# Will this change to a Trainium2 kernel pass its check?

The kernel runs 3 model parts in a row (ditl, santa, persimmon) on the 8 cores of one Trainium2 chip. It is written with Tile and Bass and kept as a source tree under src/, which a build step joins into one file. The check builds it, runs it in the instruction-level simulator with the race detector on, and compares the outputs with a reference. The source before the change passes.

## The change

~~~diff
--- a/src/ditl/attention.py
+++ b/src/ditl/attention.py
@@ -9,13 +9,6 @@
     lo, free = 64 * h, 64 - 64 * h
     queries = m.q[:, h, g].rearrange("p r i -> p (r i)")
     keys = m.k[:, h].rearrange("p g r i -> p (g r i)")
-    def score(i):
-        def f(pair, b):
-            q = queries[:, i * 128 : (i + 1) * 128]
-            return nc.tensor.matmul(pair[:, b, :], q, keys[:, b * 512 : (b + 1) * 512], start=True, stop=True)
-        return f
-    def maxima(i):
-        return lambda pair: (pair.rearrange("p b f -> p (b f)"), m.mw[:, index, free + i : free + i + 1])
     def key(j):
         def f(bank):
             last = nc.tensor.matmul(bank, keys[:, j * 128 : (j + 1) * 128], queries, start=True, stop=True)
@@ -47,33 +40,47 @@
         nc.scalar.wait_ge(s.pe.sem, s.pe.up(last))
         s.act.up(nc.scalar.copy(mix[:], t))
         s.free(s.act, mix)
-    return Unit([score(i) for i in range(4)], [maxima(i) for i in range(4)], turn, shift, [key(j) for j in range(8)], weigh, norm, after if h else None)
-def half(env, m, s, g):
-    nc, read = env.nc, []
-    for p in range(2):
-        pair = env.arena.bank(2 * p, 2)
-        for b in range(2):
-            q = m.q[:, 0, 0].rearrange("p r i -> p (r i)")[:, (2 * p + b) * 128 : (2 * p + b + 1) * 128]
-            last = nc.tensor.matmul(pair[:, b, :], q, m.k[:, 0, g].rearrange("p r i -> p (r i)"), start=True, stop=True)
-        nc.vector.wait_ge(s.pe.sem, s.pe.up(last))
-        read.append(s.dve.up(nc.vector.tensor_reduce(out=m.mx[:, g, 2 * p : 2 * p + 2], in_=pair, axis=AX, op=MAX, negate=True)))
-    return read
+    return Unit(turn, shift, [key(j) for j in range(8)], weigh, norm, after if h else None)
+def maxima(env, m, s, g, step, b, i):
+    nc, pair = env.nc, env.arena.bank(2 * (step % 2), 2)
+    flat = lambda t, rows, h, part: t[rows, h, part].rearrange("p r i -> p (r i)")
+    for h in range(2):
+        rows = slice(64 * h, 64 * h + 64)
+        last = nc.tensor.matmul(pair[:, h, :], flat(m.q, rows, h, g)[:, i * 128 : (i + 1) * 128], flat(m.k, rows, h, b), start=True, stop=True)
+    nc.vector.wait_ge(s.pe.sem, s.pe.up(last))
+    return s.dve.up(nc.vector.tensor_reduce(out=m.mx[:, g, b, :, i], in_=pair, axis=AX, op=MAX, negate=True))
+def combine(env, m, s, g):
+    env.nc.vector.wait_ge(s.dve.sem, s.dve.n)
+    for h in range(2):
+        out = m.mw[:, 2 * g + h, 64 - 64 * h : 68 - 64 * h]
+        n = s.dve.up(env.nc.vector.tensor_tensor(out=out, in0=m.mx[:, g, 0, h], in1=m.mx[:, g, 1, h], op=MIN))
+    return n
+def first(env, m, s, b):
+    read = [0, 0]
+    if s.act.n:
+        env.nc.tensor.wait_ge(s.act.sem, s.act.n)
+    for i in range(4):
+        env.nc.tensor.wait_ge(s.dve.sem, read[i % 2])
+        read[i % 2] = maxima(env, m, s, 0, i, b, i)
+    s.free(s.pe, m.q, m.k, *env.arena.banks(0, 2))
+    s.free(s.dve, m.mx, *env.arena.banks(0, 2))
 def early(env, m):
     with section(env, "a_early", 1) as s:
-        half(env, m, s, 0)
-        s.free(s.pe, m.q, m.k, *env.arena.banks(0, 2))
-        s.free(s.dve, m.mx, *env.arena.banks(0, 2))
+        first(env, m, s, 0)
 def run(env, m):
     nc, c = env.nc, env.consts
-    def first(s):
-        read = half(env, m, s, 1)
+    def start(s):
         qkv.last(env, m, s)
-        nc.vector.wait_ge(s.dve.sem, read[1])
-        return read, s.dve.up(nc.vector.tensor_tensor(out=m.mw[:, 0, 64:68], in0=m.mx[:, 0], in1=m.mx[:, 1], op=MIN))
+        queries.append(s.act.n)
+        return combine(env, m, s, 0)
+    def scores(u):
+        nc.tensor.wait_ge(s.act.sem, queries[0])
+        return maxima(env, m, s, 1, u, u % 2, u // 2)
+    queries = []
     with section(env, "a_attention", 1) as s:
         p = Pipeline(env, s, cfg.SCALE)
         late = {(3, 2): lambda: mod.gate(env, m, s, 0, 2, nc.vector)}
-        p.run([unit(env, m, g, h) for g in range(2) for h in range(2)], first, late, lambda bank: warm.half(env, bank))
+        p.run([unit(env, m, g, h) for g in range(2) for h in range(2)], start, scores, lambda: combine(env, m, s, 1), late, lambda bank: warm.half(env, bank))
         s.free(s.pe, m.q, m.k, m.v, m.pt, m.mw, m.mixq, c.ident, c.ones, c.blocks, *env.arena.banks(0))
         s.free(s.dve, m.q, m.mw, m.mx, m.rec, m.mixq, c.blocks, *env.arena.banks(0, 2, 6, 7))
         s.free(s.act, m.pt, *env.arena.banks(4, 5), at=max(p.freed))
--- a/src/ditl/layer.py
+++ b/src/ditl/layer.py
@@ -48,7 +48,7 @@
     warm.up(env, 14, 5)
     qkv.first(env, m)
     attention.early(env, m)
-    qkv.second(env, m)
+    qkv.second(env, m, lambda s: attention.first(env, m, s, 1))
     env.stream.behind(m.xt)
     weights.mod(env, 1)
     weights.out(env)
--- a/src/ditl/pipeline.py
+++ b/src/ditl/pipeline.py
@@ -1,9 +1,9 @@
-from src.common.types import ACT, AX, BF16, MAX
+from src.common.types import ACT, BF16
 TURNED = slice(448, 512)
+SCORES = {(0, 0): 0, (0, 2): 1, (0, 4): 2, (0, 6): 3, (1, 0): 4, (1, 1): 5, (1, 3): 6, (1, 5): 7}
 class Unit:
-    def __init__(self, scores, maxima, turn, shift, keys, weigh, norm, after=None):
-        self.scores, self.maxima, self.turn, self.shift = scores, maxima, turn, shift
-        self.keys, self.weigh, self.norm, self.after = keys, weigh, norm, after
+    def __init__(self, turn, shift, keys, weigh, norm, after=None):
+        self.turn, self.shift, self.keys, self.weigh, self.norm, self.after = turn, shift, keys, weigh, norm, after
 class Pipeline:
     def __init__(self, env, s, scale):
         self.env, self.nc, self.s, self.scale = env, env.nc, s, scale
@@ -12,21 +12,9 @@
         self.late = None
     def out(self, k):
         return self.env.arena.bank(6 + k % 2)
-    def score(self, units, k, step):
-        if k >= len(units):
-            return
-        nc, s, unit, i = self.nc, self.s, units[k], step // 2
-        pair = self.env.arena.bank(2 * (i % 2), 2)
-        if step % 2 == 0:
-            nc.tensor.wait_ge(s.dve.sem, self.read[i % 2])
-        last = unit.scores[i](pair, step % 2)
-        if step % 2:
-            nc.vector.wait_ge(s.pe.sem, s.pe.up(last))
-            src, dst = unit.maxima[i](pair)
-            self.read[i % 2] = self.maxed = s.dve.up(nc.vector.tensor_reduce(out=dst, in_=src, axis=AX, op=MAX, negate=True))
     def turn(self, unit, k):
         nc, s, t = self.nc, self.s, self.out(k)[:, TURNED].bitcast(BF16)
-        nc.tensor.wait_ge(s.dve.sem, self.maxed)
+        nc.tensor.wait_ge(s.dve.sem, self.maxed[k // 2])
         nc.tensor.wait_ge(s.act.sem, self.copied)
         nc.vector.wait_ge(s.pe.sem, s.pe.up(unit.turn(t)))
         self.ready = s.dve.up(unit.shift(t))
@@ -38,12 +26,10 @@
             nc.vector.wait_ge(s.pe.sem, s.pe.up(last))
             unit.norm(s, self.out(k))
             self.late = (unit, self.out(k), s.dve.n) if unit.after else None
-    def run(self, units, first, steps, idle):
+    def run(self, units, start, scores, combine, steps, idle):
         nc, s = self.nc, self.s
-        self.read, self.maxed = first(s)
+        self.maxed = [start(s), None]
         self.turn(units[0], 0)
-        for step in range(2):
-            self.score(units, 1, step)
         before, normed = None, [0, 0]
         for k, unit in enumerate(units):
             if k:
@@ -62,14 +48,19 @@
                     nc.tensor.wait_ge(s.act.sem, self.copied)
                     idle(6 + (k + 1) % 2)
                     self.turn(units[k + 1], k + 1)
-                self.score(units, k + 1 + (j > 5), (j + 2) % 8)
+                if (k, j) in SCORES:
+                    step = SCORES[k, j]
+                    nc.tensor.wait_ge(s.dve.sem, self.read[step % 2])
+                    self.read[step % 2] = scores(step)
+                    if step == 7:
+                        self.maxed[1] = combine()
                 if before:
                     self.weigh(units, *before)
                     normed[before[0] % 2] = s.dve.n if before[1] == 7 else normed[before[0] % 2]
                 before = (k, j, self.freed[b])
                 if (k, j) in steps:
                     steps[k, j]()
-                elif k + 1 == len(units):
+                elif k > 1:
                     idle(0)
                 if j == 2 and self.late:
                     late, bank, count = self.late
--- a/src/ditl/plan.py
+++ b/src/ditl/plan.py
@@ -35,7 +35,7 @@
     "mw": ([128, 4, 128], BF16, A + 54 * KB + 256),
     "mixq": ([128, 8, 128], BF16, A + 55 * KB + 256),
     "rec": ([128, 4, 4], F32, A + 57 * KB + 256),
-    "mx": ([128, 2, 4], F32, A + 57 * KB + 320),
+    "mx": ([128, 2, 2, 2, 4], F32, A + 57 * KB + 320),
     "mix0": ([128, 512], BF16, A + 58 * KB),
     "mix1": ([128, 512], BF16, A + 59 * KB),
     **{f"mixes{g}": ([128, 8, 64], BF16, A + (60 + g) * KB) for g in range(2)},
--- a/src/ditl/qkv.py
+++ b/src/ditl/qkv.py
@@ -8,7 +8,6 @@
 def prepare(env, m):
     nc = env.nc
     for h, lo in ((0, 64), (1, 0)):
-        nc.vector.memset(m.q[lo : lo + 64, h], 0.0)
         nc.vector.memset(m.k[lo : lo + 64, h], 1.0)
     nc.vector.memset(m.mw[:], 0.0)
 def fold(env, m, which):
@@ -58,10 +57,12 @@
                 s.act.up(nc.scalar.activation(out, src, ACT.Identity, bias=bias))
         for up in {nc.vector: s.dve, nc.scalar: s.act}[engines[0]], {nc.vector: s.dve, nc.scalar: s.act}[engines[1]]:
             s.free(up, (m.q, m.k)[i], *self.env.arena.banks(b))
-    def values(self, b):
+    def values(self, b, between=None):
         nc, m, s, c, ps = self.nc, self.m, self.s, self.env.consts, self.env.arena.bank(b)
         nc.tensor.matmul(ps.rearrange("p (j f) -> p j f", j=4), c.ones[0:1, :], m.vrow[:].unsqueeze(1).broadcast_to([1, 4, 128]), start=True, stop=False, skip_group_check=True)
         for j in range(4):
+            if j == 2 and between:
+                between(s)
             for k in range(8):
                 for r in range(2):
                     last = nc.tensor.matmul(ps[64 * r : 64 * r + 64, 128 * j : 128 * j + 128], self.xs[:, 2 * j + r, k, :], m.wf[:, V, k, :], start=False, stop=k == 7, skip_group_check=True)
@@ -80,12 +81,12 @@
         half.turned(Q, 1, (nc.vector, nc.scalar))
         half.values(4)
         free(env, m, s, m.xs0, (0, 4))
-def second(env, m):
+def second(env, m, between):
     nc = env.nc
     with section(env, "a_qkv1", 0) as s:
         half = Half(env, m, s, 1)
-        half.turned(K, 5, (nc.vector, nc.scalar))
-        half.values(6)
+        half.turned(K, 5, (nc.scalar, nc.scalar))
+        half.values(6, between)
         free(env, m, s, m.xs1, (5, 6))
 def last(env, m, s):
     half = Half(env, m, s, 1)
~~~

## Review

The diff moves the score maxima of attention into qkv.second and the first pipeline units. What does src/ditl/attention.py hold before the change, and which waits guard the scores there?

~~~text
$ cat -n src/ditl/attention.py | sed -n '1,80p'
1	from src.ditl.pipeline import Pipeline, Unit
2	from src.common import warm
3	from src.common.section import section
4	from src.common.types import AX, BF16, MAX, MIN, MUL
5	from src.ditl import config as cfg
6	from src.ditl import mod, qkv
7	def unit(env, m, g, h):
8	    nc, c, index = env.nc, env.consts, 2 * g + h
9	    lo, free = 64 * h, 64 - 64 * h
10	    queries = m.q[:, h, g].rearrange("p r i -> p (r i)")
11	    keys = m.k[:, h].rearrange("p g r i -> p (g r i)")
12	    def score(i):
13	        def f(pair, b):
14	            q = queries[:, i * 128 : (i + 1) * 128]
15	            return nc.tensor.matmul(pair[:, b, :], q, keys[:, b * 512 : (b + 1) * 512], start=True, stop=True)
16	        return f
17	    def maxima(i):
18	        return lambda pair: (pair.rearrange("p b f -> p (b f)"), m.mw[:, index, free + i : free + i + 1])
19	    def key(j):
20	        def f(bank):
21	            last = nc.tensor.matmul(bank, keys[:, j * 128 : (j + 1) * 128], queries, start=True, stop=True)
22	            return last, bank, m.pt[:, index % 2, j, :]
23	        return f
24	    def turn(t):
25	        return nc.tensor.transpose(t, m.mw[:, index, :], c.ident[:])
26	    def shift(t):
27	        out = queries[free : free + 64].rearrange("p (b f) -> p b f", b=4)
28	        src = t[free : free + 64].unsqueeze(1).broadcast_to([64, 4, 128])
29	        return nc.vector.tensor_tensor(out=out, in0=src, in1=c.blocks[free : free + 64], op=MUL)
30	    def weigh(j, bank):
31	        for i in range(4):
32	            last = nc.tensor.matmul(bank[:, 65 * i : 65 * i + 65], m.pt[:, index % 2, j, i * 128 : (i + 1) * 128], m.v[:, j, h, :],
33	                                    start=j == 0 and i == 0, stop=j == 7, skip_group_check=True)
34	        return last
35	    def norm(s, bank):
36	        out = bank[:, 0:260].rearrange("p (t f) -> p t f", t=4)
37	        rec = m.rec[:, index, :]
38	        n = s.dve.up(nc.vector.reciprocal(rec, out[:, :, 64]))
39	        nc.vector.wait_ge(s.dve.sem, n)
40	        s.dve.up(nc.vector.tensor_tensor(out=m.mixq[:, 4 * g : 4 * g + 4, lo : lo + 64], in0=out[:, :, 0:64],
41	                                         in1=rec.unsqueeze(2).broadcast_to([128, 4, 64]), op=MUL))
42	    def after(s, bank, n):
43	        t, mix = bank.bitcast(BF16)[:, 0:512], (m.mix0, m.mix1)[g]
44	        nc.tensor.wait_ge(s.dve.sem, n)
45	        for i in range(4):
46	            last = nc.tensor.transpose(t[:, i * 128 : (i + 1) * 128], m.mixq[:, 4 * g + i, :], c.ident[:])
47	        nc.scalar.wait_ge(s.pe.sem, s.pe.up(last))
48	        s.act.up(nc.scalar.copy(mix[:], t))
49	        s.free(s.act, mix)
50	    return Unit([score(i) for i in range(4)], [maxima(i) for i in range(4)], turn, shift, [key(j) for j in range(8)], weigh, norm, after if h else None)
51	def half(env, m, s, g):
52	    nc, read = env.nc, []
53	    for p in range(2):
54	        pair = env.arena.bank(2 * p, 2)
55	        for b in range(2):
56	            q = m.q[:, 0, 0].rearrange("p r i -> p (r i)")[:, (2 * p + b) * 128 : (2 * p + b + 1) * 128]
57	            last = nc.tensor.matmul(pair[:, b, :], q, m.k[:, 0, g].rearrange("p r i -> p (r i)"), start=True, stop=True)
58	        nc.vector.wait_ge(s.pe.sem, s.pe.up(last))
59	        read.append(s.dve.up(nc.vector.tensor_reduce(out=m.mx[:, g, 2 * p : 2 * p + 2], in_=pair, axis=AX, op=MAX, negate=True)))
60	    return read
61	def early(env, m):
62	    with section(env, "a_early", 1) as s:
63	        half(env, m, s, 0)
64	        s.free(s.pe, m.q, m.k, *env.arena.banks(0, 2))
65	        s.free(s.dve, m.mx, *env.arena.banks(0, 2))
66	def run(env, m):
67	    nc, c = env.nc, env.consts
68	    def first(s):
69	        read = half(env, m, s, 1)
70	        qkv.last(env, m, s)
71	        nc.vector.wait_ge(s.dve.sem, read[1])
72	        return read, s.dve.up(nc.vector.tensor_tensor(out=m.mw[:, 0, 64:68], in0=m.mx[:, 0], in1=m.mx[:, 1], op=MIN))
73	    with section(env, "a_attention", 1) as s:
74	        p = Pipeline(env, s, cfg.SCALE)
75	        late = {(3, 2): lambda: mod.gate(env, m, s, 0, 2, nc.vector)}
76	        p.run([unit(env, m, g, h) for g in range(2) for h in range(2)], first, late, lambda bank: warm.half(env, bank))
77	        s.free(s.pe, m.q, m.k, m.v, m.pt, m.mw, m.mixq, c.ident, c.ones, c.blocks, *env.arena.banks(0))
78	        s.free(s.dve, m.q, m.mw, m.mx, m.rec, m.mixq, c.blocks, *env.arena.banks(0, 2, 6, 7))
79	        s.free(s.act, m.pt, *env.arena.banks(4, 5), at=max(p.freed))
80	        s.free(s.act, *env.arena.banks(6, 7))
~~~

The old score multiplied all 128 rows of m.q and m.k into a pair of banks, whose maxima went to m.mw; the diff multiplies the 64 rows of each head. Which values does Pipeline in src/ditl/pipeline.py give to read, copied and freed before its run, and in what order do its engines wait?

~~~text
$ cat -n src/ditl/pipeline.py | sed -n '1,80p'
1	from src.common.types import ACT, AX, BF16, MAX
2	TURNED = slice(448, 512)
3	class Unit:
4	    def __init__(self, scores, maxima, turn, shift, keys, weigh, norm, after=None):
5	        self.scores, self.maxima, self.turn, self.shift = scores, maxima, turn, shift
6	        self.keys, self.weigh, self.norm, self.after = keys, weigh, norm, after
7	class Pipeline:
8	    def __init__(self, env, s, scale):
9	        self.env, self.nc, self.s, self.scale = env, env.nc, s, scale
10	        self.read, self.freed = [0, 0], [0, 0]
11	        self.tiles = self.copied = 0
12	        self.late = None
13	    def out(self, k):
14	        return self.env.arena.bank(6 + k % 2)
15	    def score(self, units, k, step):
16	        if k >= len(units):
17	            return
18	        nc, s, unit, i = self.nc, self.s, units[k], step // 2
19	        pair = self.env.arena.bank(2 * (i % 2), 2)
20	        if step % 2 == 0:
21	            nc.tensor.wait_ge(s.dve.sem, self.read[i % 2])
22	        last = unit.scores[i](pair, step % 2)
23	        if step % 2:
24	            nc.vector.wait_ge(s.pe.sem, s.pe.up(last))
25	            src, dst = unit.maxima[i](pair)
26	            self.read[i % 2] = self.maxed = s.dve.up(nc.vector.tensor_reduce(out=dst, in_=src, axis=AX, op=MAX, negate=True))
27	    def turn(self, unit, k):
28	        nc, s, t = self.nc, self.s, self.out(k)[:, TURNED].bitcast(BF16)
29	        nc.tensor.wait_ge(s.dve.sem, self.maxed)
30	        nc.tensor.wait_ge(s.act.sem, self.copied)
31	        nc.vector.wait_ge(s.pe.sem, s.pe.up(unit.turn(t)))
32	        self.ready = s.dve.up(unit.shift(t))
33	    def weigh(self, units, k, j, n):
34	        nc, s, unit = self.nc, self.s, units[k]
35	        nc.tensor.wait_ge(s.act.sem, n)
36	        last = unit.weigh(j, self.out(k))
37	        if j == 7:
38	            nc.vector.wait_ge(s.pe.sem, s.pe.up(last))
39	            unit.norm(s, self.out(k))
40	            self.late = (unit, self.out(k), s.dve.n) if unit.after else None
41	    def run(self, units, first, steps, idle):
42	        nc, s = self.nc, self.s
43	        self.read, self.maxed = first(s)
44	        self.turn(units[0], 0)
45	        for step in range(2):
46	            self.score(units, 1, step)
47	        before, normed = None, [0, 0]
48	        for k, unit in enumerate(units):
49	            if k:
50	                nc.tensor.wait_ge(s.act.sem, self.freed[self.tiles % 2])
51	                idle(4 + self.tiles % 2)
52	            nc.tensor.wait_ge(s.dve.sem, self.ready)
53	            for j in range(8):
54	                b = self.tiles % 2
55	                self.tiles += 1
56	                nc.tensor.wait_ge(s.act.sem, self.freed[b])
57	                last, src, dst = unit.keys[j](self.env.arena.bank(4 + b))
58	                nc.scalar.wait_ge(s.pe.sem, s.pe.up(last))
59	                self.freed[b] = s.act.up(nc.scalar.activation(dst, src, ACT.Exp, scale=self.scale))
60	                if j == 7 and k + 1 < len(units):
61	                    nc.tensor.wait_ge(s.dve.sem, normed[(k + 1) % 2])
62	                    nc.tensor.wait_ge(s.act.sem, self.copied)
63	                    idle(6 + (k + 1) % 2)
64	                    self.turn(units[k + 1], k + 1)
65	                self.score(units, k + 1 + (j > 5), (j + 2) % 8)
66	                if before:
67	                    self.weigh(units, *before)
68	                    normed[before[0] % 2] = s.dve.n if before[1] == 7 else normed[before[0] % 2]
69	                before = (k, j, self.freed[b])
70	                if (k, j) in steps:
71	                    steps[k, j]()
72	                elif k + 1 == len(units):
73	                    idle(0)
74	                if j == 2 and self.late:
75	                    late, bank, count = self.late
76	                    late.after(s, bank, count)
77	                    self.late, self.copied = None, s.act.n
78	        self.weigh(units, *before)
79	        for _ in range(6):
80	            idle(0)
~~~

Who fills m.q and m.k is still open. Which engines write the halves of m.q and m.k in src/ditl/qkv.py, on which banks, and what does the section free there?

~~~text
$ cat -n src/ditl/qkv.py | sed -n '1,80p'
1	from src.common.section import section
2	from src.common.types import ACT, ADD, MUL
3	from src.ditl import mod
4	Q, K, V = range(3)
5	def load(env, m):
6	    for i, n in enumerate("qkv"):
7	        env.nc.sync.dma_start(out=m.b3[:, i, :], in_=env.ins[f"ditl_b_{n}"][:].unsqueeze(0))
8	def prepare(env, m):
9	    nc = env.nc
10	    for h, lo in ((0, 64), (1, 0)):
11	        nc.vector.memset(m.q[lo : lo + 64, h], 0.0)
12	        nc.vector.memset(m.k[lo : lo + 64, h], 1.0)
13	    nc.vector.memset(m.mw[:], 0.0)
14	def fold(env, m, which):
15	    nc, a, c, w = env.nc, env.arena, env.consts, env.stream.get("a_qkv")
16	    with section(env, "a_fold", which) as s:
17	        ps = a.bank(6)
18	        mod.first_columns(env, m, s, ps)
19	        ready = s.dve.n
20	        nc.scalar.wait_ge(s.dve.sem, ready)
21	        for k in range(8):
22	            scale = m.cols[:, k : k + 1]
23	            if k < 5:
24	                nc.vector.wait_ge(s.dve.sem, ready)
25	                s.dve.up(nc.vector.tensor_scalar(out=m.wf[:, :, k, :], in0=w[:, :, k, :], scalar1=scale, scalar2=None, op0=MUL))
26	            else:
27	                s.act.up(nc.scalar.activation(m.wf[:, :, k, :], w[:, :, k, :], ACT.Copy, scale=scale))
28	        nc.tensor.wait_ge(s.dve.sem, ready)
29	        for i in (Q, K):
30	            col = ps[:, 16 + i : 17 + i]
31	            for k in range(8):
32	                nc.tensor.matmul(col, w[:, i, k, :], m.sh[:, k : k + 1], start=k == 0, stop=False)
33	            nc.tensor.matmul(col, m.b3[0:1, i, :], c.ones[0:1, 0:1], start=False, stop=True)
34	        row = ps[0:1, 128:256]
35	        for k in range(8):
36	            nc.tensor.matmul(row, m.sh[:, k : k + 1], w[:, V, k, :], start=k == 0, stop=False)
37	        nc.vector.wait_ge(s.pe.sem, s.pe.up(nc.tensor.matmul(row, c.ones[0:1, 0:1], m.b3[0:1, V, :], start=False, stop=True)))
38	        s.dve.up(nc.vector.tensor_copy(m.qkb[:], ps[:, 16:18]))
39	        s.dve.up(nc.vector.tensor_copy(m.vrow[:], row))
40	        s.free(s.pe, w, m.z0, m.sh, m.b3, c.ones, *a.banks(6))
41	        s.free(s.dve, w, m.sh, m.cols, m.bm1, m.wf, m.qkb, m.vrow, *a.banks(6))
42	        s.free(s.act, w, m.cols, m.wf)
43	class Half:
44	    def __init__(self, env, m, s, g):
45	        self.env, self.m, self.s, self.g, self.nc, self.xs = env, m, s, g, env.nc, (m.xs0, m.xs1)[g]
46	    def turned(self, i, b, engines):
47	        nc, m, s, ps = self.nc, self.m, self.s, self.env.arena.bank(b)
48	        for k in range(8):
49	            last = nc.tensor.matmul(ps, m.wf[:, i, k, :], self.xs[:, :, k, :], start=k == 0, stop=k == 7)
50	        n = s.pe.up(last)
51	        for h, eng in enumerate(engines):
52	            rows = slice(64 * h, 64 * h + 64)
53	            out, src, bias = (m.q, m.k)[i][rows, h, self.g].rearrange("p r i -> p (r i)"), ps[rows], m.qkb[rows, i : i + 1]
54	            eng.wait_ge(s.pe.sem, n)
55	            if eng is nc.vector:
56	                s.dve.up(nc.vector.tensor_scalar_add(out, src, bias))
57	            else:
58	                s.act.up(nc.scalar.activation(out, src, ACT.Identity, bias=bias))
59	        for up in {nc.vector: s.dve, nc.scalar: s.act}[engines[0]], {nc.vector: s.dve, nc.scalar: s.act}[engines[1]]:
60	            s.free(up, (m.q, m.k)[i], *self.env.arena.banks(b))
61	    def values(self, b):
62	        nc, m, s, c, ps = self.nc, self.m, self.s, self.env.consts, self.env.arena.bank(b)
63	        nc.tensor.matmul(ps.rearrange("p (j f) -> p j f", j=4), c.ones[0:1, :], m.vrow[:].unsqueeze(1).broadcast_to([1, 4, 128]), start=True, stop=False, skip_group_check=True)
64	        for j in range(4):
65	            for k in range(8):
66	                for r in range(2):
67	                    last = nc.tensor.matmul(ps[64 * r : 64 * r + 64, 128 * j : 128 * j + 128], self.xs[:, 2 * j + r, k, :], m.wf[:, V, k, :], start=False, stop=k == 7, skip_group_check=True)
68	        nc.scalar.wait_ge(s.pe.sem, s.pe.up(last))
69	        s.act.up(nc.scalar.copy(m.v[:, 4 * self.g : 4 * self.g + 4, :, 0:64], ps.rearrange("p (j h f) -> p j h f", j=4, h=2)))
70	        s.free(s.act, m.v, *self.env.arena.banks(b))
71	def free(env, m, s, xs, banks):
72	    s.free(s.pe, m.wf, xs, m.vrow, env.consts.ones, *env.arena.banks(*banks))
73	    s.free(s.dve, m.qkb)
74	    s.free(s.act, m.qkb)
75	def first(env, m):
76	    nc = env.nc
77	    with section(env, "a_qkv0", 0) as s:
78	        half = Half(env, m, s, 0)
79	        half.turned(K, 0, (nc.vector, nc.scalar))
80	        half.turned(Q, 1, (nc.vector, nc.scalar))
~~~

Those lines of src/ditl/qkv.py showed K half 0 on bank 0 and Q half 0 on bank 1. What does the rest of the file do, with last in particular?

~~~text
$ cat -n src/ditl/qkv.py | sed -n '75,110p'
75	def first(env, m):
76	    nc = env.nc
77	    with section(env, "a_qkv0", 0) as s:
78	        half = Half(env, m, s, 0)
79	        half.turned(K, 0, (nc.vector, nc.scalar))
80	        half.turned(Q, 1, (nc.vector, nc.scalar))
81	        half.values(4)
82	        free(env, m, s, m.xs0, (0, 4))
83	def second(env, m):
84	    nc = env.nc
85	    with section(env, "a_qkv1", 0) as s:
86	        half = Half(env, m, s, 1)
87	        half.turned(K, 5, (nc.vector, nc.scalar))
88	        half.values(6)
89	        free(env, m, s, m.xs1, (5, 6))
90	def last(env, m, s):
91	    half = Half(env, m, s, 1)
92	    half.turned(Q, 7, (env.nc.scalar, env.nc.scalar))
93	    s.free(s.pe, m.wf, m.xs1)
94	    s.free(s.act, m.qkb)
~~~

The import in src/ditl/attention.py points to src/common/section.py. How does a section start its counts and release tiles, and can one engine free the same tile twice as the diff makes turned do?

~~~text
$ cat -n src/common/section.py | sed -n '1,80p'
1	from contextlib import contextmanager
2	ENGINES = ("pe", "act", "dve", "pool", "sp")
3	class Count:
4	    def __init__(self, sem):
5	        self.sem, self.n = sem, 0
6	    def up(self, inst, by=1):
7	        inst.then_inc(self.sem, by)
8	        self.n += by
9	        return self.n
10	class Section:
11	    def __init__(self, sems, done):
12	        self.done = done
13	        for name, sem in zip(ENGINES, sems):
14	            setattr(self, name, Count(sem))
15	    def free(self, count, *tensors, at=None):
16	        self.done.setdefault((count.sem, count.n if at is None else at), []).extend(t[:] for t in tensors)
17	@contextmanager
18	def section(env, name, which=0):
19	    done = {}
20	    s = Section(env.sems[which], done)
21	    with env.tc.tile_critical(name=name, done=done):
22	        yield s
23	        for e in ENGINES:
24	            c = getattr(s, e)
25	            if c.n:
26	                done.setdefault((c.sem, c.n), [])
~~~

The diff enlarges mx in src/ditl/plan.py. Where do mx, mix0, mw, q, k and the tiles around them lie?

~~~text
$ cat -n src/ditl/plan.py | sed -n '1,80p'
1	from src.common.types import BF16, F32, KB
2	A = 4 * KB
3	TABLE = {
4	    "x": ([128, 1024], BF16, A),
5	    "xn": ([128, 1024], BF16, A + 6 * KB),
6	    **{f"{n}{g}": ([128, 512], t, A + (at + size * g) * KB) for g in range(2) for n, t, at, size in (
7	        ("x1", F32, 2, 2), ("xn", BF16, 6, 1), ("y", BF16, 10, 1), ("ffp", BF16, 38, 1), ("xl", BF16, 70, 1), ("ffs", BF16, 78, 1), ("tmp", F32, 80, 2))},
8	    **{f"gate{i}": ([128, 512], F32, A + (68 + 4 * i) * KB) for i in range(2)},
9	    "work": ([128, 64], F32, A + 8 * KB),
10	    "own": ([128, 32], F32, A + 8 * KB + 256),
11	    "cond": ([1, 128], BF16, A + 40 * KB),
12	    "th": ([1, 128], F32, A + 41 * KB),
13	    "srow": ([1, 128], BF16, A + 42 * KB),
14	    "sc": ([128, 1], BF16, A + 8 * KB + 448),
15	    "cols": ([128, 48], F32, A + 8 * KB + 480),
16	    "bmod": ([128, 64], F32, A + 8 * KB + 672),
17	    "rows": ([64, 128], BF16, A + 9 * KB + 32),
18	    "part0": ([16, 128], BF16, A + 9 * KB + 288),
19	    "part1": ([32, 128], BF16, A + 9 * KB + 544),
20	    "pt": ([128, 2, 8, 512], BF16, A + 12 * KB),
21	    "xs0": ([128, 8, 8, 64], BF16, A + 12 * KB),
22	    "xs1": ([128, 8, 8, 64], BF16, A + 20 * KB),
23	    **{f"hid{i}": ([128, 8, 128], BF16, A + (28 + 2 * i) * KB) for i in range(4)},
24	    "wf": ([128, 3, 8, 128], BF16, A + 28 * KB),
25	    "xt": ([128, 2, 8, 64], BF16, A + 34 * KB),
26	    "sh": ([128, 8], BF16, A + 36 * KB),
27	    "bm1": ([128, 2, 8], BF16, A + 36 * KB + 32),
28	    "qkb": ([128, 2], F32, A + 36 * KB + 64),
29	    "b3": ([1, 3, 128], BF16, A + 36 * KB + 128),
30	    "vrow": ([1, 128], BF16, A + 36 * KB + 896),
31	    "brow": ([128, 1024], BF16, A + 76 * KB),
32	    "q": ([128, 2, 2, 8, 64], BF16, A + 44 * KB),
33	    "k": ([128, 2, 2, 8, 64], BF16, A + 48 * KB),
34	    "v": ([128, 8, 2, 65], BF16, A + 52 * KB),
35	    "mw": ([128, 4, 128], BF16, A + 54 * KB + 256),
36	    "mixq": ([128, 8, 128], BF16, A + 55 * KB + 256),
37	    "rec": ([128, 4, 4], F32, A + 57 * KB + 256),
38	    "mx": ([128, 2, 4], F32, A + 57 * KB + 320),
39	    "mix0": ([128, 512], BF16, A + 58 * KB),
40	    "mix1": ([128, 512], BF16, A + 59 * KB),
41	    **{f"mixes{g}": ([128, 8, 64], BF16, A + (60 + g) * KB) for g in range(2)},
42	    **{f"h2{p}{g}": ([128, 8, 64], BF16, A + (62 + 2 * i + g) * KB) for i, p in enumerate(("", "p")) for g in range(2)},
43	    "z0": ([8, 2048], BF16, A + 84 * KB),
44	    "z1": ([8, 4096], BF16, A + 88 * KB),
45	}
~~~

mx grows from A + 57 KB + 320 to an end 128 bytes later, 448, short of mix0 at A + 58 KB. Hazards open: section entry for mx and banks 0 to 3, head-row matmuls, counts in a_qkv1, idle on bank 0. The printed plan gives offsets of tiles and not what banks are. How does src/common/arena.py lay out banks and pairs, and which tile stands for bank(0, 2)?

~~~text
$ cat -n src/common/arena.py | sed -n '1,60p'
1	from src.common.types import F32, KB, P
2	SLAB = 207 * KB
3	BANK = 512
4	class Arena:
5	    def __init__(self, nc, stack):
6	        self.nc = nc
7	        self.base = -(-nc.sbuf_base // 32) * 32
8	        self.slab = stack.enter_context(nc.sbuf_tensor("slab", [P, SLAB // 4], F32))
9	        assert nc.sbuf_base == self.base + SLAB
10	        pairs = [nc.alloc_psum_tensor(f"pair{i}", [P, 2, BANK], F32) for i in range(2)]
11	        self.psum = [pairs[0], pairs[0], pairs[1], pairs[1], *(nc.alloc_psum_tensor(f"bank{i}", [P, 1, BANK], F32) for i in range(4, 8))]
12	    def place(self, name, shape, dtype, at):
13	        size = 4 if dtype == F32 else 2
14	        for d in shape[1:]:
15	            size *= d
16	        assert at % 32 == 0 and at + size <= SLAB, (name, at, size)
17	        return self.nc.alloc_sbuf_tensor_at(name, list(shape), dtype, offset=self.base + at)
18	    def table(self, layer, rows):
19	        out = Table()
20	        for name, (shape, dtype, at) in rows.items():
21	            setattr(out, name, self.place(f"{layer}_{name}", shape, dtype, at))
22	        return out
23	    def bank(self, i, n=1):
24	        return self.psum[i][:, :, :] if n == 2 else self.psum[i][:, i % 2 if i < 4 else 0, :]
25	    def banks(self, *which):
26	        return list({id(self.psum[i]): self.psum[i] for i in which}.values())
27	class Table:
28	    pass
~~~

The diff issues a score matmul of head 0 on rows 0 to 63 and one of head 1 on rows 64 to 127, with an increment on the second alone. Which pages in docs speak of row groups, tile positions or out-of-order completion on the tensor engine, or of tile_critical?

~~~text
$ grep -rnE 'row group|row-group|tile_position|out of order|out-of-order|quadrant|concurrent|tile_critical' docs
(library or docs, not printed)
~~~

The idle callback writes bank 0 for units 2 and 3 in the new order. What does warm.half write, from what operands, and does it increment a count?

~~~text
$ cat -n src/common/warm.py | sed -n '1,40p'
1	from src.common.section import section
2	def one(env, bank):
3	    c = env.consts
4	    return env.nc.tensor.matmul(env.arena.bank(bank), c.ones[:], c.blocks[:].rearrange("p b f -> p (b f)"), start=True, stop=True)
5	def half(env, bank):
6	    c = env.consts
7	    return env.nc.tensor.matmul(env.arena.bank(bank)[:, 0:256], c.ones[:], c.blocks[:, 0:2].rearrange("p b f -> p (b f)"), start=True, stop=True)
8	def pace(env, bank):
9	    def f(count, n):
10	        env.nc.tensor.wait_ge(count.sem, count.n)
11	        for _ in range(n):
12	            one(env, bank)
13	    return f
14	def up(env, n, bank, which=0):
15	    c = env.consts
16	    with section(env, "warm", which) as s:
17	        for _ in range(n):
18	            last = one(env, bank)
19	        s.pe.up(last)
20	        s.free(s.pe, c.ones, c.blocks, *env.arena.banks(bank))
~~~

Which bank does mod.gate use in src/ditl/mod.py, given that the gate runs at step (3, 2) beside bank 0?

~~~text
$ cat -n src/ditl/mod.py | sed -n '1,80p'
1	from src.common.section import section
2	from src.common.types import ACT, ADD, CORES, MUL
3	from src.ditl import config as cfg
4	TILES = (16, 32)
5	def load(env, m):
6	    env.nc.scalar.dma_start(out=m.cond[:], in_=env.ins["ditl_cond"][:, :])
7	def load_first(env, m):
8	    env.nc.sync.dma_start(out=m.bm1[:], in_=env.ins["ditl_b_mod"][0:2048].rearrange("(h p k) -> p h k", p=128, k=8))
9	def silu(env, m):
10	    nc, c, ps = env.nc, env.consts, env.arena.bank(1)[:, 0:1]
11	    nc.scalar.activation(m.th[:], m.cond[:], ACT.Tanh, scale=0.5)
12	    nc.vector.tensor_scalar(out=m.th[:], in0=m.th[:], scalar1=1.0, scalar2=0.5, op0=ADD, op1=MUL)
13	    nc.vector.tensor_tensor(out=m.srow[:], in0=m.th[:], in1=m.cond[:], op=MUL)
14	    nc.tensor.matmul(ps, m.srow[:], c.ones[0:1, 0:1], start=True, stop=True)
15	    nc.vector.tensor_copy(m.sc[:], ps)
16	def partial(env, m, s, part, ps, t):
17	    nc, c, n, w = env.nc, env.consts, TILES[part], env.stream.get(f"a_mod{part}")
18	    rows = (m.part0, m.part1)[part]
19	    for i in range(n):
20	        last = nc.tensor.matmul(ps[:, i : i + 1], w[:, i * 128 : (i + 1) * 128], m.sc[:], start=True, stop=True)
21	    nc.vector.wait_ge(s.pe.sem, s.pe.up(last))
22	    if part:
23	        own = nc.vector.scalar_tensor_tensor(out=m.own[:, 0:n], in0=m.bmod[:, 16 : 16 + n], scalar=1.0 / CORES, in1=ps[:, 0:n], op0=MUL, op1=ADD)
24	    else:
25	        own = nc.vector.tensor_copy(m.own[:, 0:n], ps[:, 0:n])
26	    nc.tensor.wait_ge(s.dve.sem, s.dve.up(own))
27	    k = s.pe.up(nc.tensor.transpose(t[0:n], m.own[:, 0:n], c.ident32[:]))
28	    s.free(s.pe, w, m.sc, m.own, c.ident32)
29	    yield
30	    nc.vector.wait_ge(s.pe.sem, k)
31	    s.dve.up(nc.vector.tensor_copy(rows[:], t[0:n]))
32	    s.free(s.dve, m.own, rows, *([m.bmod] if part else []))
33	def first_columns(env, m, s, ps):
34	    nc, c = env.nc, env.consts
35	    for h in range(2):
36	        for k in range(8):
37	            last = nc.tensor.matmul(ps[:, 8 * h + k : 8 * h + k + 1], m.z0[:, 1024 * h + k : 1024 * h + 1024 : 8], c.ones[0:8, 0:1], start=True, stop=True)
38	    nc.vector.wait_ge(s.pe.sem, s.pe.up(last))
39	    s.dve.up(nc.vector.tensor_tensor(out=m.sh[:], in0=ps[:, 0:8], in1=m.bm1[:, 0], op=ADD))
40	    s.dve.up(nc.vector.scalar_tensor_tensor(out=m.cols[:, 0:8], in0=ps[:, 8:16], scalar=1.0, in1=m.bm1[:, 1], op0=ADD, op1=ADD))
41	def columns(env, m, s):
42	    nc, c, n, first, ps = env.nc, env.consts, cfg.KT, TILES[0], env.arena.bank(7)
43	    for i in range(2 * n):
44	        at = (cfg.C_SHIFT2 - first + i) * 128
45	        last = nc.tensor.matmul(ps[:, i : i + 1], m.z1[:, at : at + 128], c.ones[0:8, 0:1], start=True, stop=True)
46	    nc.vector.wait_ge(s.pe.sem, s.pe.up(last))
47	    s.dve.up(nc.vector.tensor_copy(m.cols[:, cfg.C_SHIFT2 : cfg.C_SHIFT2 + n], ps[:, 0:n]))
48	    s.dve.up(nc.vector.tensor_scalar_add(m.cols[:, cfg.C_SCALE2 : cfg.C_SCALE2 + n], ps[:, n : 2 * n], 1.0))
49	    s.free(s.pe, m.z1, c.ones)
50	    s.free(s.dve, m.cols, *env.arena.banks(7))
51	def gate(env, m, s, g, b, engine):
52	    nc, c, out, bank = env.nc, env.consts, (m.gate0, m.gate1)[g], env.arena.bank(b)
53	    for h in range(2):
54	        first = (cfg.GATE1, cfg.GATE2)[g] - 2048 + 512 * h
55	        last = nc.tensor.matmul(bank[64 * h : 64 * h + 64], c.ones[0:8, 0:64], m.z1[:, first : first + 512], start=True, stop=True, skip_group_check=True)
56	    engine.wait_ge(s.pe.sem, s.pe.up(last))
57	    count, copy = {nc.vector: (s.dve, nc.vector.tensor_copy), nc.scalar: (s.act, nc.scalar.copy)}[engine]
58	    count.up(copy(out[:], bank))
59	    s.free(s.pe, m.z1, c.ones)
60	    s.free(count, out, *env.arena.banks(b))
61	def second(env, m):
62	    ps = env.arena.bank(7)
63	    with section(env, "a_mod1", 2) as s:
64	        for _ in partial(env, m, s, 1, ps[:, 264:296], ps[:, 296:424]):
65	            pass
66	        s.free(s.dve, *env.arena.banks(7))
~~~

banks(0, 2) gives the tensors pair0 and pair1, which hold banks 0 to 3, and mod.gate at (3, 2) writes bank 2, after the turn of unit 2 that waits for maxed[1]. The grep in docs/ pointed to lines 198, 289 and 385 of engines/01-tensor-engine.md on tiled arrays. Can a matmul on rows 64 to 127 end before one on rows 0 to 63 that stands ahead of it?

~~~text
$ cat -n docs/trainium-docs/engines/01-tensor-engine.md | sed -n '380,450p'
(library or docs, not printed)
~~~

The traces behind that page show that one increment on the last matmul waited for all of them. The two matmuls here have the same shape and each head writes its own bank, so one increment should suffice. The grep pointed to 02-tile.md § Critical sections. Which rules govern done lists, entry waits and reads of one engine's own writes across sections?

~~~text
$ cat -n docs/trainium-docs/programming-models/02-tile.md | sed -n '116,182p'
(library or docs, not printed)
~~~

The section docs say that with done= Tile orders each body instruction behind work from before the section on the same tensors, and that listed values count from the entry. Does the changed kernel pass?

## Verdict

1. The change moves group 0's key-half-1 maxima into a_qkv1 and group 1's into units 0 and 1, with 64-row matmuls, and drops q's zero memset.
2. Bytes: mx is 2*2*2*4*4 = 128 bytes, from 57 KB + 320 to + 448, before mix0 at 58 KB (plan.py 38-39).
3. q: score matmuls read only head rows; shift (attention.py 26-29) fills the other 64 rows before keys, behind ready (pipeline.py 52). Rows do not overlap.
4. Sections: a_qkv1 waits for ACT count 2 before reading k half 1. It lists q, k and pairs under PE, and mx and pairs under DVE count 4. With done=, Tile orders each body instruction behind work from before the section on the same tensors, which covers combine(0) reading mx.
5. Group 1 queries come from qkv.last on ACT; scores wait for queries[0].
6. Banks: heads write separate banks of a pair; the two matmuls have the same shape and should end in order, so one increment should suffice. Pair reuse waits on read; the section's first use gets Tile's wait.
7. Weightiest risk: idle(0) from unit 2 and gate on bank 2 at (3, 2) overwrite the last scores. turn(units[2]) at (1, 7) first waits for maxed[1], whose DVE increment follows step 7.
8. mw: both head columns are written by combine before either turn, via maxed[k // 2].
9. Duplicate free on ACT merely extends a list (section.py 16), as in last.

Forecast: passes.

## The check

~~~text
tile_stack_ditl_santa_persimmon.py: 50 modules, 2240 lines
Relative error of output 0 in the simulator: 2.437e-03
Relative error of output 1 in the simulator: 4.868e-03
Relative error of output 2 in the simulator: 5.099e-03
1 passed
~~~

## What the pass rests on

The changed kernel passed, with relative errors of 2.437e-03, 4.868e-03 and 5.099e-03. The wait in scores of src/ditl/attention.py stands between the ACT writes of group 1 queries and the first PE read of them at step (0, 0). Does the check report a race once this wait is gone?

The wait on queries[0] in scores orders the two ACT activations of qkv.last, which write the group 1 half of m.q, before the PE matmuls of maxima that read it. Tile adds no waits between instructions of one section. Before step 0 at (0, 0), PE waits for DVE counts and for ACT values that are still 0, so nothing else covers the two activations. At j = 2 the wait on freed already covers them. Without the line, the step 0 matmuls should race with the ACT writes of m.q.

~~~diff
--- a/src/ditl/attention.py
+++ b/src/ditl/attention.py
@@ -74,7 +74,6 @@
         queries.append(s.act.n)
         return combine(env, m, s, 0)
     def scores(u):
-        nc.tensor.wait_ge(s.act.sem, queries[0])
         return maxima(env, m, s, 1, u, u % 2, u // 2)
     queries = []
     with section(env, "a_attention", 1) as s:
~~~

Likely a data race: the race detector should stop the run with a RaceCondition on a_q, between an ACT activation from turned in src/ditl/qkv.py and a PE matmul of maxima in src/ditl/attention.py at step 0.

~~~text
tile_stack_ditl_santa_persimmon.py: 50 modules, 2239 lines
E   concourse.bass_interp.WorkerRaceCondition: Worker process crashed during simulation: 1 (exit code 1), 2 (exit code 1), 3 (exit code 1), 4 (exit code 1), 5 (exit code 1), 6 (exit code 1), 7 (exit code 1), 8 (exit code 1)
E   Worker 1 raised bass_rust.RaceCondition: Single-core race (core 0)
E   READ(timed_kernel/a_q_144) without proper synchronization with prior op WRITE(timed_kernel/a_q_144) which is Activation instruction #19, but this READ is only synchronized with Activation instructions through #18.
E   Prior Instruction I-844 : ACT Activation wait:S[DVE_88]>=8 out=[dt.bfloat16@timed_kernel/a_q_144_set+512:[[2048, 64], [1, 512]]] in=[dt.float32@bank7_set:[[512, 64], [1, 512]], dt.float32@timed_kernel/a_qkb_140_set:[[2, 64], [1, 1]], 1, 0] func=ActivationFunctionType.Identity  update:S[act1]++1 layer=timed_kernel
E   Current Instruction I-861 :  PE Matmult wait:S[dve1]>=13 out=[dt.float32@pair0_set:[[1024, 128], [1, 512]]] in=[dt.bfloat16@timed_kernel/a_k_145_set:[[2048, 64], [1, 512]], dt.bfloat16@timed_kernel/a_q_144_set+512:[[2048, 64], [1, 128]]] start_tensor_calc=True stop_tensor_calc=True tile_size=(64, 128) tile_position=(0, 0)  layer=timed_kernel
E   Prior WRITE AP: PhysicalAccessPattern(ap=[[2048, 64], [1, 512]], offset=512, dtype=dt.bfloat16, dynamic_ap_info=None, memref='timed_kernel/a_q_144', memsetref='timed_kernel/a_q_144_set', shape_register=None, bass_ap=None)
E   Current READ AP: PhysicalAccessPattern(ap=[[2048, 64], [1, 128]], offset=512, dtype=dt.bfloat16, dynamic_ap_info=None, memref='timed_kernel/a_q_144', memsetref='timed_kernel/a_q_144_set', shape_register=None, bass_ap=None)
E   Shadow view of prior WRITE:611
E   Shadow view of current READ:614
E   Prior Instruction Traceback:
E     File "test_sim_stack_ditl_santa_persimmon.py", line 1161, in test_tile_stack_ditl_santa_persimmon
E       _rtest()
E     File "test_sim_stack_ditl_santa_persimmon.py", line 867, in test_tile_stack_ditl_santa_persimmon
E       _ret = tile_stack_ditl_santa_persimmon_kernel(tc, ins, outs)
E     File "src/main.py:25, in tile_stack_ditl_santa_persimmon_kernel
E       schedule__run(env)
E     File "src/schedule.py:5, in schedule__run
E       ditl_layer__run(env, santa_layer__load, persimmon_weights__keys)
E     File "src/ditl/layer.py:29, in ditl_layer__run
E       ditl_layer__attention_half(env, cc, load_next)
E     File "src/ditl/layer.py:59, in ditl_layer__attention_half
E       ditl_attention__run(env, m)
E     File "src/ditl/attention.py:82, in ditl_attention__run
E       p.run([ditl_attention__unit(env, m, g, h) for g in range(2) for h in range(2)], start, scores, lambda: ditl_attention__combine(env, m, s, 1), late, lambda bank: common_warm__half(env, bank))
E     File "src/ditl/pipeline.py:31, in run
E       self.maxed = [start(s), None]
E     File "src/ditl/attention.py:73, in start
E       ditl_qkv__last(env, m, s)
E     File "src/ditl/qkv.py:93, in ditl_qkv__last
E       half.turned(ditl_qkv__Q, 7, (env.nc.scalar, env.nc.scalar))
E     File "src/ditl/qkv.py:57, in turned
E       s.act.up(nc.scalar.activation(out, src, common_types__ACT.Identity, bias=bias))
E   Current Instruction Traceback:
E     File "test_sim_stack_ditl_santa_persimmon.py", line 1161, in test_tile_stack_ditl_santa_persimmon
E       _rtest()
E     File "test_sim_stack_ditl_santa_persimmon.py", line 867, in test_tile_stack_ditl_santa_persimmon
E       _ret = tile_stack_ditl_santa_persimmon_kernel(tc, ins, outs)
E     File "src/main.py:25, in tile_stack_ditl_santa_persimmon_kernel
E       schedule__run(env)
E     File "src/schedule.py:5, in schedule__run
...
E     File "src/ditl/attention.py:49, in ditl_attention__maxima
E       last = nc.tensor.matmul(pair[:, h, :], flat(m.q, rows, h, g)[:, i * 128 : (i + 1) * 128], flat(m.k, rows, h, b), start=True, stop=True)
E   caused by RuntimeError: in instruction I-861: OpDebugInfo(OpDebugInfoData { op_name: None, tensorizer_id: None, filename: Some("tile_stack_ditl_santa_persimmon.py"), lineno: Some(598), bass_funcname: Some("ditl_attention__maxima"), kernel_name: Some("test_tile_stack_ditl_santa_persimmon:timed_kernel"), 
E   (The other workers' errors are in this exception's `raised`, and on stderr.)
1 failed
~~~

## Why

In src/ditl/attention.py, scores makes PE wait on s.act.sem for queries[0], the ACT count after qkv.last wrote the group 1 half of m.q. With that line removed, the run ended in a RaceCondition on a_q: the PE matmul from maxima was synchronized with Activation instructions only through #18, and #19 was the write. The run with the line passed. The runs isolate this wait alone; the wait for the key half in first, the read waits on the pairs and the wait for maxed before the turn of unit 2 were not removed.

In the source before the change and in the version that passed, a PE wait for an ACT count that includes qkv.last's writes stood ahead of the first PE matmul that read group 1's m.q; the version without such a wait there failed.

Read before the verdict: src/ditl/attention.py:1-80, src/ditl/pipeline.py:1-80, src/ditl/qkv.py:1-80, src/ditl/qkv.py:75-110, src/common/section.py:1-80, src/ditl/plan.py:1-80, src/common/arena.py:1-60, src/common/warm.py:1-40, src/ditl/mod.py:1-80, docs/trainium-docs/engines/01-tensor-engine.md:380-450, docs/trainium-docs/programming-models/02-tile.md:116-182.
